# Will this change to a Trainium2 kernel pass its check?

The kernel runs 3 model parts in a row (dino, conformer, roberta) on the 8 cores of one Trainium2 chip. It is written with Tile and Bass and kept as a source tree under src/, which a build step joins into one file. The check builds it, runs it in the instruction-level simulator with the race detector on, and compares the outputs with a reference. The source before the change passes.

## The change

~~~diff
--- a/src/conformer/mlp.py
+++ b/src/conformer/mlp.py
@@ -114,12 +114,12 @@
             return self.down_matmuls(accs[i], 0, lo, n, first=False, last=False)
         c.stream.hold(multiply(0))
         multiply(1)
-        add(0, 3, 1)
-        self.moments.count(accs[0])
+        for i in (0, 1):
+            add(i, 3, 1)
+            self.moments.count(accs[i])
         save(0)
         multiply(2)
-        for i in (1, 2):
-            add(i, 3, 1)
-            self.moments.count(accs[i])
+        add(2, 3, 1)
+        self.moments.count(accs[2])
         return lambda: save(1, 2)
 
--- a/src/conformer/mlp_1.py
+++ b/src/conformer/mlp_1.py
@@ -55,7 +55,7 @@
         c.prog.preload(ACTF.Sqrt)
         save_rest = mlp.down_own_whole("b_f1down", c.xs[0])
         c.f1down.end()
-        keep_warm(c, 6)
+        keep_warm(c, 5)
         c.m = mlp.moments.finish(SQRT)
         save_rest()
         c.stream.upto(c.wv, depth=STEADY)
~~~

## Review

The change reorders add and moments.count around save(0) and multiply(2) in src/conformer/mlp.py and lowers keep_warm from 6 to 5 in src/conformer/mlp_1.py. What do the accs tiles look like in the unchanged mlp.py?

~~~text
$ cat -n src/conformer/mlp.py | sed -n '1,80p'
1	from src.common.matmul import Columns, accumulate, activate, add_rows, bank_slices
2	from src.common.names import ACTF, ALU, BF16, P
3	from src.common.order import Done, HandOff, Waits, fill_and_empty
4	from src.conformer.config import NT, QT, SLOTS
5	from src.conformer.norm import moments
6	from src.conformer.traffic import send_part
7	COLS = ((0, 512), (512, 320), (832, 192))
8	class Mlp:
9	    def __init__(self, c, name, up, down, bias):
10	        self.c, self.nc, self.name, self.up, self.down, self.bias, self.h = c, c.nc, name, up, down, bias, c.h
11	        self.hid = [c.ph.tile([P, QT, P], BF16, f"{name}_hid{j}") for j in range(SLOTS)]
12	    def hidden(self, j, banks, per=4):
13	        w_of, h_of = (lambda k, m: self.up(k, m * P, P)), (lambda k: self.h[j][:, k, :])
14	        return Columns(self.nc, bank_slices(banks, P, per), per, w_of, h_of, NT)
15	    def up_begin(self, j):
16	        return self.hidden(j, [self.c.acc2(f"{self.name}_up{j}")])
17	    def up_slot(self, j, between):
18	        sums = self.hidden(j, [self.c.acc(f"{self.name}_up{j}{half}") for half in range(2)])
19	        sums.whole(*range(0, 4))
20	        between()
21	        sums.whole(*range(4, 8))
22	        self.silu(j, sums)
23	    def silu(self, j, sums, tiles=range(QT)):
24	        pairs = [(m, (self.hid[j][:, m, :], sums.dst[m])) for m in tiles]
25	        return activate(self.nc, ACTF.Silu, pairs, lambda m: self.c.vec(self.bias, m))
26	    def up_slots_alone(self, slots):
27	        c = self.c
28	        accs = [c.acc2(f"{self.name}_up{j}") for j in slots[:2]]
29	        def group(j, sums, m):
30	            tiles = range(m, m + 4)
31	            return (lambda: sums.whole(*tiles)), (lambda: self.silu(j, sums, tiles)), [self.hid[j]] if m else []
32	        groups = [group(j, sums, m) for j, sums in self.hidden_of(slots, accs) for m in (0, 4)]
33	        read = [*self.up.tiles(), *(self.h[j] for j in slots)]
34	        fill_and_empty(c, f"{self.name}_up", groups, 4, read, [*accs, c.vec.block_of(self.bias).cols])
35	    def hidden_of(self, slots, accs):
36	        return [(j, self.hidden(j, [accs[i % 2]])) for i, j in enumerate(slots)]
37	    def down_matmuls(self, out, j, lo, n, **ends):
38	        hid_of, w_of = (lambda k: self.hid[j][:, k, :]), (lambda k: self.down(k, lo, n))
39	        return accumulate(self.nc, out, hid_of, w_of, range(QT), **ends)
40	    def down_others(self, sent, beside=None):
41	        c, nc = self.c, self.nc
42	        order = (2, 3, 1)
43	        parts = {j: [c.ph.tile([P, 512], BF16, f"{self.name}_part{j}{half}") for half in range(2)] for j in order}
44	        accs = [[c.acc(f"{self.name}_dn{i}{half}") for half in range(2)] for i in range(2)]
45	        pe, engines, copies = Waits(nc.tensor), (nc.vector, nc.scalar), (nc.vector.tensor_copy, nc.scalar.copy)
46	        hands = [HandOff(c.counters, name, pe, Waits(e)) for name, e in zip(("up", "side"), engines)]
47	        done = Done()
48	        with c.tc.tile_critical(name=f"{self.name}_down", done=done):
49	            for i, j in enumerate(order):
50	                for half, (hand, copy) in enumerate(zip(hands, copies)):
51	                    acc, part = accs[i % 2][half][:], parts[j][half]
52	                    hand.run(lambda: self.down_matmuls(acc, j, half * 512, 512), lambda: copy(part[:], acc), ahead=2)
53	                    done.at(hand.emptied, hand.n, part)
54	                    if beside and not half and i < 2:
55	                        beside()
56	            for half, hand in enumerate(hands):
57	                done.at(hand.filled, 3, *self.down.tiles(), *(self.hid[j] for j in order))
58	                done.at(hand.emptied, 3, accs[0][half], accs[1][half])
59	            if beside:
60	                done.at(hands[0].emptied, 3, c.diag, c.consts.ident, c.vec.block_of("taps").cols)
61	        for j in order:
62	            for half in range(2):
63	                send_part(c, self.name, j, half, parts[j][half][:], sent)
64	        self.parts = [t[:] for pair in parts.values() for t in pair]
65	    def join_parts(self, into, of):
66	        to, part = (self.c.part[j][:].rearrange("p a b -> p (a b)") for j in (into, of))
67	        self.nc.vector.tensor_tensor(to, to, part, op=ALU.add)
68	    def own_accs(self):
69	        self.moments = moments(self.c, len(COLS))
70	        for i, (_, n) in enumerate(COLS):
71	            yield self.c.acc(f"{self.name}_own{i}")[:, 0:n]
72	    def part(self, j, lo, n):
73	        half, at = divmod(lo, 512)
74	        return self.c.part[j][:, half, at : at + n]
75	    def split_pre(self):
76	        c, cols = self.c, slice(*COLS[0])
77	        self.nc.scalar.copy(c.x_hi[:, cols], c.pre[:, cols])
78	        self.nc.vector.tensor_tensor(c.x_lo[:, cols], c.pre[:, cols], c.x_hi[:, cols], op=ALU.subtract)
79	    def down_own(self, *slots):
80	        c, nc = self.c, self.nc
~~~

Lines 68-71 show one c.acc tile per COLS entry, and one moments object with three COLS entries; the reordered code lies further down. How do multiply, add and save of down_own_whole order their engines, and is there a critical section around them?

~~~text
$ cat -n src/conformer/mlp.py | sed -n '79,130p'
79	    def down_own(self, *slots):
80	        c, nc = self.c, self.nc
81	        accs = list(self.own_accs())
82	        def finish(i, *slots):
83	            lo, n = COLS[i]
84	            for j in slots:
85	                add_rows(nc, accs[i], c.consts.half_ident[:], self.part(j, lo, n), last=j == slots[-1])
86	            if i == 0:
87	                return self.moments.count(accs[0])
88	            x, pre = c.x[:, lo : lo + n], c.pre[:, lo : lo + n]
89	            nc.vector.tensor_tensor(x, accs[i], pre, op=ALU.add)
90	            self.moments.count(x)
91	        for i in (0, 1):
92	            self.down_matmuls(accs[i], 0, *COLS[i], last=False)
93	        for part in (c.x_hi, c.x_lo):
94	            add_rows(nc, accs[0], c.consts.ident[:], part[:, 0 : COLS[0][1]])
95	        finish(0, *slots)
96	        finish(1, *slots)
97	        self.down_matmuls(accs[2], 0, *COLS[2], last=False)
98	        finish(2, *slots)
99	        return lambda cols: accs[0][:, cols] if cols.stop <= COLS[0][1] else c.x[:, cols]
100	    def down_own_whole(self, bias, base):
101	        c, nc = self.c, self.nc
102	        accs = list(self.own_accs())
103	        def add(i, *slots):
104	            for j in slots:
105	                add_rows(nc, accs[i], c.consts.half_ident[:], self.part(j, *COLS[i]), last=j == 1)
106	        def save(*groups):
107	            for i in groups:
108	                lo, n = COLS[i]
109	                nc.scalar.copy(c.x[:, lo : lo + n], accs[i])
110	        def multiply(i):
111	            lo, n = COLS[i]
112	            c.along.spread(bias, accs[i], lo, last=False, half=True)
113	            add_rows(nc, accs[i], c.consts.ident[:], base[:, lo : lo + n])
114	            return self.down_matmuls(accs[i], 0, lo, n, first=False, last=False)
115	        c.stream.hold(multiply(0))
116	        multiply(1)
117	        add(0, 3, 1)
118	        self.moments.count(accs[0])
119	        save(0)
120	        multiply(2)
121	        for i in (1, 2):
122	            add(i, 3, 1)
123	            self.moments.count(accs[i])
124	        return lambda: save(1, 2)
~~~

The change also lowers keep_warm from 6 to 5 in src/conformer/mlp_1.py at line 58. What stands ahead of and behind this call, and which tiles and streams are released around it?

~~~text
$ cat -n src/conformer/mlp_1.py | sed -n '1,80p'
1	from src.common.names import ACTF, ALU, BF16, P
2	from src.common.norm import SQRT
3	from src.common.stream import EASY, STEADY
4	from src.conformer.config import D, NT, TAPS
5	from src.conformer.mlp import Mlp
6	from src.conformer.norm import keep_warm, turn_of
7	def slot_turn(c, j, m):
8	    turn = turn_of(c, f"x{j}", m, "g_f1", "b_f1", lambda k: c.h[j][:, k, :])
9	    turn.normalize(slice(0, D), c.xs[j][:])
10	    return turn
11	def mlp_1(c, own_turn, beside):
12	    nc = c.nc
13	    with c.areas["mlp"] as c.ph:
14	        c.turn_block(0)
15	        mlp = c.mlp = Mlp(c, "f1", c.f1up, c.f1down, "b_f1up")
16	        c.stream.upto(c.wo.loads[3], behind=own_turn.moments.last, depth=STEADY)
17	        beside()
18	        c.diag = c.areas["taps"].tile([P, TAPS * NT, P], BF16, "diag")
19	        turns = {0: own_turn}
20	        def normed(j, m):
21	            turns[j] = slot_turn(c, j, m)
22	        def turned(j, act=True):
23	            for k in (0, 4):
24	                turns[j].turn(range(k, k + 4))
25	            for k in range(NT):
26	                turns[j].read(k, act and k >= 4)
27	        own, partner = mlp.up_begin(0), mlp.up_begin(1)
28	        turned(0)
29	        own.by_k(0, 1, 2, 3)
30	        normed(1, c.inputs.finish(1))
31	        turned(1)
32	        normed(2, c.inputs.finish(2))
33	        for sums, k in ((partner, 0), (partner, 1), (partner, 2), (own, 4), (partner, 3), (own, 5), (partner, 4)):
34	            sums.by_k(k)
35	        third = c.inputs.finish(3)
36	        turned(2)
37	        for sums, k in ((own, 6), (partner, 5), (own, 7), (partner, 6), (partner, 7)):
38	            sums.by_k(k)
39	        normed(3, third)
40	        c.turn_block(2)
41	        c.prog.preload(ACTF.Silu)
42	        mlp.silu(0, own)
43	        mlp.silu(1, partner)
44	        c.double_rotary()
45	        mlp.up_slot(2, lambda: turned(3, act=False))
46	        c.turn_vectors()
47	        c.along.make_half_selectors(c.areas["parameters"])
48	        nc.vector.tensor_scalar(mlp.hid[0][:], mlp.hid[0][:], 0.5, None, ALU.mult)
49	        mlp.up_slots_alone((3,))
50	        c.f1up.end()
51	        c.stream.upto(c.wo, depth=EASY)
52	        c.more_taps(30)
53	        mlp.down_others("p_sent", lambda: c.more_taps(21))
54	        mlp.join_parts(3, 2)
55	        c.prog.preload(ACTF.Sqrt)
56	        save_rest = mlp.down_own_whole("b_f1down", c.xs[0])
57	        c.f1down.end()
58	        keep_warm(c, 6)
59	        c.m = mlp.moments.finish(SQRT)
60	        save_rest()
61	        c.stream.upto(c.wv, depth=STEADY)
62	        c.exchange.sent("p_sent", mlp.parts, block=True)
63	    c.x_in.lease.end()
~~~

In place of lines 115-124, the change keeps count order 0, 1, 2 and moves add(1) with its count ahead of save(0) and multiply(2). Open hazards: PE order against arriving parts, accumulation groups sharing a PSUM bank, and keep_warm matmuls. What does keep_warm, imported from src/conformer/norm.py, write?

~~~text
$ cat -n src/conformer/norm.py | sed -n '1,60p'
1	from src.common.matmul import add_rows
2	from src.common.names import ACTF, ALU, BF16, P
3	from src.common.norm import SQRT, Moments
4	from src.common.turns import Turn
5	from src.conformer.config import D, EPS
6	def moments(c, chunks=2, at_once=2):
7	    return Moments(c.prog, c.areas["work"], chunks, EPS, at_once=at_once)
8	class InputMoments:
9	    def __init__(self, c):
10	        self.c, self.of = c, [moments(c, at_once=len(c.xs)) for _ in c.xs]
11	    def count(self, i, *slots):
12	        for j in slots:
13	            self.of[j].count(self.c.xs[j][:].rearrange("p (s a b) -> p a s b", s=2, a=2)[:, i])
14	    def finish(self, j):
15	        self.count(1, j)
16	        return self.of[j].finish(SQRT)
17	def turn_of(c, name, m, gain, shift, dst_of, func=ACTF.Identity):
18	    rows = c.areas["rows"].tile([P, D], BF16, f"rows_{name}", tag="rows")
19	    affine = lambda k: (c.vec(gain, k), c.vec(shift, k))
20	    return Turn(c.prog, rows, m, lambda n: c.acc(f"turned_{name}", BF16), dst_of, affine, func=func)
21	def split(c):
22	    c.nc.scalar.copy(c.x_hi[:], c.x[:])
23	    return lambda: c.nc.vector.tensor_tensor(c.x_lo[:], c.x[:], c.x_hi[:], op=ALU.subtract)
24	class ResidualSums:
25	    def __init__(self, c, lhs_of, w_of, bias, groups, bank_of):
26	        self.c, self.lhs_of, self.w_of, self.bias, self.groups, self.bank_of = c, lhs_of, w_of, bias, groups, bank_of
27	        self.accs, self.moments = [], moments(c, len(groups))
28	    def begin(self, i):
29	        c, (lo, n) = self.c, self.groups[i]
30	        self.accs.append(self.bank_of(i)[:, 0:n])
31	        c.along.spread(self.bias, self.accs[i], lo, last=False)
32	        for part in (c.x_hi, c.x_lo):
33	            add_rows(c.nc, self.accs[i], c.consts.ident[:], part[:, lo : lo + n])
34	    def mm(self, i, k, last=False):
35	        lo, n = self.groups[i]
36	        return self.c.nc.tensor.matmul(self.accs[i], self.lhs_of(k), self.w_of(k, lo, n), start=False, stop=last)
37	    def all_mm(self, k, last=False):
38	        return [self.mm(i, k, last) for i in range(len(self.accs))][0]
39	    def count(self, i):
40	        return self.moments.count(self.accs[i])
41	    def save(self, *groups):
42	        cols = [slice(lo, lo + n) for lo, n in self.groups]
43	        return [self.c.nc.scalar.copy(self.c.x[:, cols[i]], self.accs[i]) for i in groups]
44	def keep_warm(c, n):
45	    return c.prog.warm(n, c.acc("warm")[:])
~~~

down_own_whole uses accumulate and add_rows, imported from src/common/matmul.py. Which start and stop flags do they set, and do they touch anything besides the accumulator?

~~~text
$ cat -n src/common/matmul.py | sed -n '1,80p'
1	from src.common.names import ACTF, ALU, P
2	def accumulate(nc, out, lhs_of, rhs_of, ks, first=True, last=True, **how):
3	    for i, k in enumerate(ks):
4	        mm = nc.tensor.matmul(out, lhs_of(k), rhs_of(k), start=first and i == 0, stop=last and i == len(ks) - 1, **how)
5	    return mm
6	def add_rows(nc, out, ident, rows, first=False, last=False):
7	    return nc.tensor.matmul(out, ident, rows, start=first, stop=last)
8	def warm(nc, zeros, acc, n):
9	    last = None
10	    for _ in range(n):
11	        last = nc.tensor.matmul(acc, zeros[:, 0:P], zeros[:, 0 : acc.shape[1]], start=True, stop=True)
12	    return last
13	def bank_slices(tiles, n, per):
14	    out = []
15	    for t in tiles:
16	        for bank in range(t.shape[1] // 512):
17	            out += [t[:, bank * 512 + i * n : bank * 512 + (i + 1) * n] for i in range(per)]
18	    return out
19	class Columns:
20	    def __init__(self, nc, dst, per, w_of, h_of, kt):
21	        self.nc, self.dst, self.per, self.w_of, self.h_of, self.kt = nc, dst, per, w_of, h_of, kt
22	    def by_k(self, *ks):
23	        for k in ks:
24	            for j, out in enumerate(self.dst):
25	                ends = dict(start=k == 0 and j % self.per == 0, stop=k == self.kt - 1)
26	                mm = self.nc.tensor.matmul(out, self.w_of(k, j), self.h_of(k), skip_group_check=True, **ends)
27	        return mm
28	    def rest(self, ks, js):
29	        for j in js:
30	            w_of = lambda k: self.w_of(k, j)
31	            mm = accumulate(self.nc, self.dst[j], w_of, self.h_of, ks, first=False, skip_group_check=True)
32	        return mm
33	    def whole(self, *js):
34	        for j in js or range(len(self.dst)):
35	            mm = accumulate(self.nc, self.dst[j], lambda k: self.w_of(k, j), self.h_of, range(self.kt))
36	        return mm
37	def turn_tiles(nc, dst_of, src_of, ident, ks):
38	    for k in ks:
39	        last = nc.tensor.transpose(dst_of(k), src_of(k), ident)
40	    return last
41	def copy(nc, out, in_, on_act):
42	    return nc.scalar.copy(out, in_) if on_act else nc.vector.tensor_copy(out, in_)
43	def add_bias(nc, out, in_, bias, on_act):
44	    if on_act:
45	        return nc.scalar.activation(out, in_, ACTF.Identity, bias=bias)
46	    return nc.vector.tensor_scalar(out, in_, bias, None, ALU.add)
47	def activate(nc, func, pairs, bias_of):
48	    for j, (out, in_) in pairs:
49	        last = nc.scalar.activation(out, in_, func, bias=bias_of(j))
50	    return last
51	def scale_and_shift(nc, out, in_, gain, shift, on_act, func=ACTF.Identity):
52	    if on_act:
53	        return nc.scalar.activation(out, in_, func, bias=shift, scale=gain)
54	    assert func == ACTF.Identity
55	    return nc.vector.tensor_scalar(out, in_, gain, shift, ALU.mult, ALU.add)
~~~

add_rows takes its start and stop flags from the caller, and accumulate derives them from the caller's first and last; they write to out alone. warm runs n matmuls that start and stop alone, so its count changes no flag. keep_warm takes a fresh c.acc tile. Where is acc set on the conformer's c, and how large is its area?

~~~text
$ grep -rnE 'acc2? *=|acc2?\b.*lambda|def __getattr__|banks=|Area\(|half_ident|def warm|def acc|turn_block|\bacc\b' src/conformer
src/conformer/norm.py:20:    return Turn(c.prog, rows, m, lambda n: c.acc(f"turned_{name}", BF16), dst_of, affine, func=func)
src/conformer/norm.py:45:    return c.prog.warm(n, c.acc("warm")[:])
src/conformer/mlp_1.py:14:        c.turn_block(0)
src/conformer/mlp_1.py:40:        c.turn_block(2)
src/conformer/mlp.py:18:        sums = self.hidden(j, [self.c.acc(f"{self.name}_up{j}{half}") for half in range(2)])
src/conformer/mlp.py:44:        accs = [[c.acc(f"{self.name}_dn{i}{half}") for half in range(2)] for i in range(2)]
src/conformer/mlp.py:51:                    acc, part = accs[i % 2][half][:], parts[j][half]
src/conformer/mlp.py:52:                    hand.run(lambda: self.down_matmuls(acc, j, half * 512, 512), lambda: copy(part[:], acc), ahead=2)
src/conformer/mlp.py:71:            yield self.c.acc(f"{self.name}_own{i}")[:, 0:n]
src/conformer/mlp.py:85:                add_rows(nc, accs[i], c.consts.half_ident[:], self.part(j, lo, n), last=j == slots[-1])
src/conformer/mlp.py:105:                add_rows(nc, accs[i], c.consts.half_ident[:], self.part(j, *COLS[i]), last=j == 1)
src/conformer/project.py:18:        turned = c.acc(f"{self.tag}rot{heads}")[:, 0 : n * P]
src/conformer/project.py:35:        acc = Columns(nc, bank_slices([c.acc(f"qacc{lo}")], P, n), n, lambda k, h: c.wq(k, (lo + h) * P, P), h_of, NT)
src/conformer/project.py:36:        acc.whole()
src/conformer/project.py:37:        second_raw.append(second.read(lo, acc.dst, second_raw.pop() if i == 3 else None))
src/conformer/project.py:48:        acc = c.acc(f"vacc{lo}")[:, 0:512]
src/conformer/project.py:50:        accumulate(nc, acc, h_of, w_of, range(at), last=False)
src/conformer/project.py:52:        accumulate(nc, acc, h_of, w_of, range(at, NT), first=False)
src/conformer/project.py:53:        nc.scalar.copy(v_send[:, lo : lo + 512], acc)
src/conformer/mlp_2.py:43:            bank = c.acc(f"{name}{lo}")[:]
src/conformer/plan.py:10:    Area("parameters", 9, whole=True),
src/conformer/plan.py:11:    Area("keep", 35, whole=True),
src/conformer/plan.py:12:    Area("work", 2, whole=True),
src/conformer/plan.py:13:    Area("rows", 4, bufs=2),
src/conformer/plan.py:14:    Area("taps", 18),
src/conformer/plan.py:15:    Area("mlp", 20),
src/conformer/plan.py:16:    Area("attention", 36),
src/conformer/plan.py:17:    Area("conv", 9),
src/conformer/plan.py:18:    Area("singles", banks=4, bufs=4),
src/conformer/plan.py:19:    Area("doubles", banks=4, bufs=2),
src/conformer/plan.py:29:        self.lease = prog.arena.areas("conformer", Area("x_in", 2 * SLOTS))["x_in"]
src/conformer/plan.py:69:    def acc(self, name, dtype=F32):
src/conformer/plan.py:71:    def acc2(self, name):
src/conformer/plan.py:81:    def turn_block(self, i):
src/conformer/plan.py:82:        self.vec.make(i, self.acc(f"rowsT{i}", BF16), self.consts.ident, self.areas["parameters"])
src/conformer/plan.py:89:        turned = self.acc("rotT", BF16)
src/conformer/plan.py:101:        self.turn_block(1)
src/conformer/conv.py:13:    acc = [c.acc2("pw01")] if outer else [c.acc(f"pw{pairs[0]}g"), c.acc(f"pw{pairs[0]}v")]
src/conformer/conv.py:15:    dst = bank_slices(acc, P, per)
src/conformer/conv.py:64:        accs = [c.acc2("cv0"), c.acc("cv1"), c.acc("cv2")]
(45 lines in all)
~~~

The parts go out through send_part, imported from src/conformer/traffic.py. Which transfers fill c.part for the reads in add(0), add(1) and add(2)?

~~~text
$ cat -n src/conformer/traffic.py | sed -n '1,60p'
1	from src.common.exchange import HALF, Transfer
2	from src.common.home import HOME_SENT
3	from src.common.names import CORES, P, tile_of
4	from src.conformer.config import HALO_TILES, HANDED
5	_PARTS = tuple(f"p{j}{half}" for j in (1, 2, 3) for half in range(2))
6	QUERY_STEPS = ((0,), (1,), (2, 3), (4, 5, 6, 7))
7	EARLY = (
8	    *(f"f1_{t}" for t in _PARTS), ("p_sent", "q_sent", "mix_sent"), *(f"q{i}" for i in range(len(QUERY_STEPS))),
9	    "k", "v", *(f"mix{s}" for s in range(1, CORES)),
10	)
11	LATE = (
12	    *(f"f2_h{j}" for j in (1, 2, 3)), *(f"f2_{t}" for t in _PARTS), *(f"halo{g}" for g in range(len(HALO_TILES))),
13	    *(f"x{i}" for i in range(len(HANDED))),
14	)
15	def open_early(c):
16	    recv = [t[:] for t in (c.q_recv, c.k_recv, c.v_recv, c.mix_recv, *c.part.values())]
17	    c.exchange.open(recv, EARLY)
18	def open_late(c, next_x, next_recv, again, own):
19	    recv = [t[:] for t in (*c.halo_recv, *c.h[1:], *c.part.values())]
20	    both = [*zip(LATE, again), *LATE[len(again) :]]
21	    c.exchange.open([*recv, next_x[:, 1, :], *next_recv, c.home.landed], [*both, "sent", HOME_SENT, "out", *own])
22	def slot(j):
23	    return (j + 1) % CORES
24	def share_tokens(c):
25	    c.exchange.go(*(Transfer.across(f"f2_h{j}", j, (c.h[j][:], c.h[0][:]), sent="sent") for j in (1, 2, 3)))
26	def send_part(c, name, j, half, src, sent):
27	    c.exchange.go(Transfer.across(f"{name}_p{j}{half}", j, (c.part[j][:, half, :], src), sent=sent))
28	def all_to_all(c, name, dst, src):
29	    c.exchange.all_to_all(name, dst, src, "R p S n -> S p R n")
30	def send_queries(c, src):
31	    def group(i, steps):
32	        to = lambda rank, j: (rank - slot(j)) % CORES
33	        sends = lambda rank: [(to(rank, j), c.q_recv[:, slot(j), :], src[:, to(rank, j), :]) for j in steps]
34	        return Transfer(f"q{i}", sends, engines=HALF, sent="q_sent")
35	    c.exchange.go(*(group(i, steps) for i, steps in enumerate(QUERY_STEPS)))
36	def send_mix(c, j, src):
37	    s = CORES - j
38	    sends = lambda rank: [((rank + j) % CORES, c.mix_recv[:, s, :], src)]
39	    c.exchange.go(Transfer(f"mix{s}", sends, engines=HALF, sent="mix_sent"))
40	def send_halo(c, g):
41	    recv, src, shape = c.halo_recv[g], c.edges[g], c.edges[g].shape
42	    zeros = c.consts.zeros[:, 0 : shape[2] * shape[3]].rearrange("p (a b) -> p a b", b=shape[3])
43	    def sends(rank):
44	        left, right, tile = src[:, 0, :, :], src[:, 1, :, :], tile_of(rank)
45	        first, last = tile == 0, tile == CORES - 1
46	        to_left = (rank, recv[:, 0, :, :], zeros) if first else (tile_of(tile - 1), recv[:, 1, :, :], left)
47	        to_right = (rank, recv[:, 1, :, :], zeros) if last else (tile_of(tile + 1), recv[:, 0, :, :], right)
48	        return [to_left, to_right]
49	    c.exchange.go(Transfer(f"halo{g}", sends, acquire=[recv[:]], engines=HALF, sent="sent"))
50	def hand_over(c, next_x, i):
51	    cols = slice(*HANDED[i])
52	    c.exchange.go(Transfer.across(f"x{i}", 1, (next_x[:, 1, cols], next_x[:, 0, cols]), sent=HOME_SENT))
53	def send_home(c, next_x):
54	    rows = lambda rank: slice(P * tile_of(rank), P * (tile_of(rank) + 1))
55	    home = lambda landed, rank: [(0, landed[rows(rank), :], next_x[:, 0, :])]
56	    c.exchange.go(c.home.transfer("out", home))
~~~

acc and acc2 are defined in src/conformer/plan.py at lines 69 and 71 over areas of four banks each, with four and two buffers. Does the ring of singles let the fourth tile, warm, share a bank with own0 to own2?

~~~text
$ cat -n src/conformer/plan.py | sed -n '24,103p'
24	    ("b_q", "b_k", "b_v", "g_a", "b_a", "g_c", "b_c", "b_pw1", "g_dw", "b_dw"),
25	    ("b_f1up", "g_f2", "b_f2", "b_f2up", "taps"),
26	)
27	class Input:
28	    def __init__(self, prog):
29	        self.lease = prog.arena.areas("conformer", Area("x_in", 2 * SLOTS))["x_in"]
30	        self.tiles = [self.lease.tile([P, D], BF16, f"x_{j}") for j in range(SLOTS)]
31	class Conformer(Layer):
32	    def __init__(self, prog, ins, out, x_in):
33	        super().__init__(prog, "conformer", AREAS, ins, out)
34	        self.x_in, self.xs = x_in, x_in.tiles
35	        self.diagonals = 0
36	        self.plan_loads()
37	    def plan_loads(self):
38	        w = lambda name, per: weight(name, self.ins[name], per)
39	        self.f1up, self.f1down, self.wk, self.wq = w("w_f1up", 1), w("w_f1down", 2), w("w_k", 2), w("w_q", 2)
40	        self.wv, self.wp1, self.wp2, self.f2up, self.f2down = (
41	            w("w_v", 2), w("w_pw1", 1), w("w_pw2", 2), w("w_f2up", 1), w("w_f2down", 2)
42	        )
43	        head = lambda s: self.ins["w_o"][bass.ds((self.prog.rank + s) % CORES * P, P), :]
44	        slots = [Load(f"w_o{s}", [P, 1, D], lambda t, s=s: [(t[:, 0], head(s))]) for s in range(CORES)]
45	        self.wo = Weight("w_o", slots, 1)
46	        late = (self.wo, self.wv, self.wp1, self.wp2, self.f2up, self.f2down)
47	        vectors = self._vectors()
48	        self.last_vector = vectors[-1]
49	        self.stream.plan(self.f1up, *vectors, self.f1down, self.wk, self.wq, *late)
50	    def _vectors(self):
51	        ins, area = self.ins, self.areas["parameters"]
52	        self.vec = ColumnBlocks(self.nc, ins, *((names, P) for names in VECTOR_BLOCKS))
53	        self.along = RowVectors(self.nc, {n: ins[n] for n in ALONG_FREE})
54	        rot = self.rot_in = area.tile([P, 2, 64], BF16, "rot_in")
55	        rotary = fill("rotary", rot, *((rot[:, i, :], ins[n][:, :]) for i, n in enumerate(("cos", "sin"))))
56	        return [*self.vec.loads(area), rotary, self.along.load(area)]
57	    def place(self):
58	        keep = self.areas["keep"]
59	        self.h = [keep.tile([P, NT, P], BF16, f"h{j}") for j in range(SLOTS)]
60	        self.part = {j: keep.tile([P, 2, 512], BF16, f"part{j}") for j in (1, 2, 3)}
61	        self.q_recv, self.k_recv, self.v_recv, self.mix_recv = (
62	            keep.tile([P, CORES, P], BF16, f"{t}_recv") for t in ("q", "k", "v", "mix")
63	        )
64	        self.x = keep.tile([P, D], F32, "x")
65	        self.x_hi, self.x_lo = (keep.tile([P, D], BF16, f"x_{part}") for part in ("hi", "lo"))
66	        self.pre = keep.tile([P, D], F32, "pre")
67	        sides = lambda name: [keep.tile([P, 2, b - a, HALO], BF16, f"{name}{a}") for a, b in HALO_TILES]
68	        self.halo_recv, self.edges = sides("halo_recv"), sides("edge")
69	    def acc(self, name, dtype=F32):
70	        return self.areas["singles"].tile([P, 512 if dtype == F32 else 1024], dtype, name, tag="single")
71	    def acc2(self, name):
72	        return self.areas["doubles"].tile([P, 1024], F32, name, tag="double")
73	    def make_constants(self):
74	        self.consts.more()
75	        self.consts.epsilon(EPS)
76	        self.swap = self.areas["parameters"].tile([P, P], BF16, "swap")
77	        self.nc.gpsimd.memset(self.swap[:], 0.0)
78	        for base in (-64, 64):
79	            ones_at(self.nc, self.swap[:], base, [[-1, P]])
80	        self.along.make_selectors(self.areas["parameters"])
81	    def turn_block(self, i):
82	        self.vec.make(i, self.acc(f"rowsT{i}", BF16), self.consts.ident, self.areas["parameters"])
83	    def double_rotary(self):
84	        self.rot_twice = self.areas["parameters"].tile([P, 2, 2, 64], BF16, "rot_twice")
85	        self.nc.vector.tensor_copy(self.rot_twice[:], self.rot_in[:].unsqueeze(2).broadcast_to([P, 2, 2, 64]))
86	    def turn_rotary(self):
87	        nc = self.nc
88	        self.cosT, self.sinT = (self.areas["parameters"].tile([P, P], BF16, n) for n in ("cosT", "sinT"))
89	        turned = self.acc("rotT", BF16)
90	        for i in range(2):
91	            both = self.rot_twice[:, i, :, :].rearrange("p a b -> p (a b)")
92	            nc.tensor.transpose(turned[:, i * P : (i + 1) * P], both, self.consts.ident[:])
93	        nc.vector.tensor_copy(self.cosT[:], turned[:, 0:P])
94	        nc.vector.tensor_scalar(self.sinT[0:64, :], turned[0:64, P : 2 * P], -1.0, None, ALU.mult)
95	        nc.vector.tensor_copy(self.sinT[64:P, :], turned[64:P, P : 2 * P])
96	    def scaled(self, name, first, factor, out_name):
97	        out = self.areas["parameters"].tile([P, NT], F32, out_name)
98	        self.nc.vector.tensor_scalar(out[:], self.vec(name, first, NT), factor, None, ALU.mult)
99	        return out
100	    def turn_vectors(self):
101	        self.turn_block(1)
102	        self.turn_rotary()
103	        self.neg_bq = self.scaled("b_q", 0, -Q_SCALE, "neg_bq")
~~~

The change leaves the order in which own0 to own2 and warm are taken from the four singles as it was. src/conformer/traffic.py sends the parts half by half through c.exchange.go, and imports Transfer from src/common/exchange.py. How do go and sent wait for part arrival and p_sent?

~~~text
$ cat -n src/common/exchange.py | sed -n '68,135p'
68	        for arm in self.tc.SwitchCoreId(list(engines), n=NODE):
69	            yield arm, arm.logical % CORES
70	    def go(self, *transfers, announce=True):
71	        uneven = [t for t in transfers if announce and len(set(t.counts)) > 1]
72	        for arm, rank in self.arms(ENG.Pool):
73	            for t in transfers:
74	                for copy in t.table[rank]:
75	                    self._send(arm, *copy, t)
76	            for t in uneven:
77	                if t.counts[rank]:
78	                    self.cc.wait_entry_barrier(synchronizes=[])
79	                    self._arrival(t, t.counts[rank])
80	        for t in transfers:
81	            if t.sent:
82	                left = self.leaving.setdefault(t.sent, [0] * CORES)
83	                for rank in range(CORES):
84	                    left[rank] += t.leaving(rank)
85	            if announce and t not in uneven:
86	                self._arrival(t, t.counts[0])
87	    def _send(self, arm, to, dst, src, engines, transfer):
88	        pa = core_of_rank(arm, to)
89	        self.cc.remote_dma(
90	            dst,
91	            src,
92	            remote_sem=self.sems[transfer.sem],
93	            pid=pa.pnc,
94	            routing_id=pa.rid,
95	            dma_engine_mask=engine_mask(arm, to) & engines,
96	            local_sem=self.sems[transfer.sent] if transfer.sent else None,
97	        )
98	    def _arrival(self, transfer, count):
99	        self.cc.wait_inc(self.sems[transfer.sem], count, acquire=transfer.acquire)
100	    def arrived(self, *transfers):
101	        counts = [sum(t.counts[rank] for t in transfers) for rank in range(CORES)]
102	        assert len({t.sem for t in transfers}) == 1 and len(set(counts)) == 1, counts
103	        self._arrival(transfers[0], counts[0])
104	    def sent(self, name, srcs, block=False):
105	        counts = self.leaving.pop(name)
106	        wait = lambda n: self.cc.wait_inc(self.sems[name], n, acquire_for_writing=srcs, block_collective=block)
107	        if len(set(counts)) == 1:
108	            return wait(counts[0])
109	        for _, rank in self.arms(ENG.Pool):
110	            if counts[rank]:
111	                wait(counts[rank])
112	    def all_to_all(self, sem, dst, src, pattern):
113	        inc = self.cc.remote_dma_broadcast_einops(dst, src, remote_sem=self.sems[sem], rearrange=pattern)
114	        self.cc.wait_inc(self.sems[sem], inc, acquire=[dst])
~~~

The exchange uses one semaphore per part half, waited on by acquire tile. Does src/ fix instruction order with manual_schedule or another TileContext setting, and who uses the shared counts?

~~~text
$ grep -rnE 'manual_schedule|TileContext|high_priority|tile_set|HandOff\(|fill_and_empty\(|tile_critical|sem_clear|counters\.count|bufs_auto|auto_bufs' src
src/dino/attention.py:17:        self.k, count = k, k.counters.count
src/dino/attention.py:93:    with k.tc.tile_critical(name="attention", done=done):
src/schedule.py:26:        with tc.manual_schedule():
src/common/stream.py:76:        with self.tc.tile_critical(name=load.name, done={(sem, 16 * len(copies)): [load.tile]}) as section:
src/common/order.py:41:        self.filled, self.emptied = (counters.count(n) for n in HAND_OFFS[name])
src/common/order.py:54:def fill_and_empty(layer, name, groups, ahead, read, touched):
src/common/order.py:56:    hand, done = HandOff(layer.counters, "up", Waits(nc.tensor), Waits(nc.scalar)), Done()
src/common/order.py:57:    with layer.tc.tile_critical(name=name, done=done):
src/roberta/ffn.py:52:        fill_and_empty(k, f"up_{self.layer}_{X}_{chunks[0]}", groups, nb, read, touched)
src/conformer/mlp.py:34:        fill_and_empty(c, f"{self.name}_up", groups, 4, read, [*accs, c.vec.block_of(self.bias).cols])
src/conformer/mlp.py:46:        hands = [HandOff(c.counters, name, pe, Waits(e)) for name, e in zip(("up", "side"), engines)]
src/conformer/mlp.py:48:        with c.tc.tile_critical(name=f"{self.name}_down", done=done):
~~~

src/schedule.py line 26 opens manual_schedule. What does src/schedule.py place after mlp_1, and what does manual_schedule enclose?

~~~text
$ cat -n src/schedule.py | sed -n '15,80p'
15	from src.dino.ln2 import oproj_ln2_gate_up
16	from src.dino.plan import Dino
17	from src.dino.start import ln1_and_qk
18	from src.dino.traffic import arrived, open_attention, open_mlp
19	from src.roberta.plan import Roberta
20	from src.roberta.stages import layers
21	from src.roberta.start import prepare
22	from src.roberta.traffic import AGAIN, OWN
23	def run(tc, ins, outs):
24	    with contextlib.ExitStack() as stack:
25	        schedule = Schedule(Program(tc, stack), ins, outs)
26	        with tc.manual_schedule():
27	            schedule.run_dino()
28	            schedule.run_conformer()
29	            schedule.run_roberta()
30	class Schedule:
31	    def __init__(self, prog, ins, outs):
32	        self.prog, self.ins, self.outs = prog, ins, outs
33	        self.stream, self.backlog = prog.stream, prog.backlog
34	    def run_dino(self):
35	        k = self.dino = Dino(self.prog, self.ins[0], self.outs[0])
36	        k.place_attention()
37	        open_attention(k)
38	        ln1_and_qk(k)
39	        attend(k)
40	        k.place_mlp()
41	        x_in = Input(self.prog)
42	        open_mlp(k, x_in.tiles)
43	        oproj_ln2_gate_up(k)
44	        self.prog.read_sides(self.prog.nc.scalar)
45	        rest_of_hidden(k)
46	        self.conformer = Conformer(self.prog, self.ins[1], self.outs[1], x_in)
47	        self.conformer.place()
48	        self.conformer.make_constants()
49	        self.stream.upto(self.conformer.f1up, depth=BRISK)
50	        self.stream.upto(self.conformer.last_vector, depth=EASY)
51	        mlp_down(k, self.beside_down)
52	    def beside_down(self, i):
53	        c = self.conformer
54	        if i == 5:
55	            self.prog.preload(ACTF.Sqrt)
56	        elif i == 7:
57	            c.inputs = InputMoments(c)
58	            arrived(self.dino, 0)
59	            c.inputs.count(0, 0, 1)
60	        elif i == 8:
61	            c.inputs.count(0, 2, 3)
62	        elif i == 10:
63	            arrived(self.dino, 2)
64	            self.own_turn = slot_turn(c, 0, c.inputs.finish(0))
65	    def run_conformer(self):
66	        c = self.conformer
67	        self.backlog.add(self.dino.home)
68	        open_early(c)
69	        mlp_1(c, self.own_turn, lambda: self.backlog.run(3))
70	        attention(c, lambda: self.backlog.run(3))
71	        self.roberta = Roberta(self.prog, self.ins[2], self.outs[2])
72	        recv = [*(t[:] for t in self.roberta.recv), self.roberta.landing[:], self.roberta.home.landed]
73	        open_late(c, self.roberta.x_in, recv, AGAIN, OWN)
74	        convolution(c)
75	        mlp_2(c, self.roberta.x_in, self.beside_mlp_2)
76	        self.backlog.add(c.home)
77	    def beside_mlp_2(self, what):
78	        if what == "up":
79	            self.stream.upto(self.roberta.w[0, "w_q"], depth=EASY)
80	            prepare(self.roberta)
~~~

src/schedule.py lines 26-29 put the whole of run_dino, run_conformer and run_roberta inside manual_schedule. What do docs say of the order under manual_schedule and of done counts?

~~~text
$ grep -rnE 'manual_schedule|done=|tile_critical\(' docs
(library or docs, not printed)
~~~

The Tile page says that inside a manual_schedule region opened without engines=, as here, each engine issues in written order while Tile adds the data waits, and done values count from a section's entry, so sections may share a semaphore. That leaves one question for the check: does the moved add(1) and count, with five warm matmuls, run clean and give equal outputs?

## Verdict

1. The change puts add(1) and count(accs[1]) before save(0) and multiply(2), and runs five warm matmuls instead of six. src/schedule.py line 26 fixes written order per engine; Tile still adds data waits.
2. Values: each accumulator keeps spread, base rows, down matmuls, parts 3 and 1 (stop at j == 1). The count order stays 0, 1, 2, and save(0), save(1, 2) cover the three groups.
3. Banks: plan.py line 69 takes own0 to own2 and warm under one tag of four singles, requested in unchanged order. Warm matmuls start and stop alone (matmul.py line 11).
4. Deadlock: the tensor queue now waits for the second half of part 1 before multiply(2); the wait for the join into part 3 stood ahead of multiply(2) already, through add(0). The sends and the join are written earlier, at mlp_1.py lines 53-54, and nothing read makes them wait for multiply(2). This risk weighs most; it is closed on those lines.
5. Semaphores: parts have separate names per half (traffic.py line 5). Values in done= count from section entry, and the moved code marks no count. hold still gets multiply(0).
6. Reuse of f1down and mlp bytes: Tile likely orders it by address; its source for that was not read, so this stays open with little weight.

Forecast: passes.

## The check

~~~text
tile_stack_dino_conformer_roberta.py: 47 modules, 3704 lines
Relative error of output 0 in the simulator: 2.993e-03
Relative error of output 1 in the simulator: 4.729e-03
Relative error of output 2 in the simulator: 6.872e-03
1 passed
~~~

## What the pass rests on

The changed kernel passed, and its relative errors stay below 0.007. Safety rests on the wait that gives add(1) the arrived second half of part 1. Where does lib/concourse/tile.py define wait_inc and say what acquire covers?

~~~text
$ grep -rnE 'def wait_inc|acquire_for_writing|acquire:|acquire=' lib/concourse/tile.py
(library or docs, not printed)
~~~

The grep found wait_inc at lib/concourse/tile.py line 727. What does an arrival with a shorter acquire leave unordered, and is a narrower acquire refused?

~~~text
$ cat -n lib/concourse/tile.py | sed -n '727,806p'
(library or docs, not printed)
~~~

The send of parts passes no acquire of its own in src/conformer/traffic.py, so Transfer takes the destinations. How does the page around lib/concourse/tile.py line 629 tie an arrival to the buffers named in acquire?

~~~text
$ cat -n lib/concourse/tile.py | sed -n '618,690p'
(library or docs, not printed)
~~~

By the docstring of wait_inc, this core's later accesses to the buffers named in acquire wait for the arrivals, among other effects that it lists, and those lines show no refusal of a different buffer. This patch lets the f1 arrival for slot 1, half 1 name mix_recv in place of its destination. Does the early add(1) then read ahead of the peer's write?

Transfer acquires its destination by default, so the tensor engine's read of part 1, half 1 in add(1) waits for the f1_p11 arrival. The change brings this read ahead of multiply(2), soon after add(0), and part 1 is sent last in the order 2, 3, 1. With mix_recv named for that arrival, nothing that was read orders add(1) after the peer's write. The kernel should fail with a data race between that remote write and the matmul read, or with a read of bytes not yet written.

~~~diff
--- a/src/conformer/traffic.py
+++ b/src/conformer/traffic.py
@@ -24,7 +24,8 @@
 def share_tokens(c):
     c.exchange.go(*(Transfer.across(f"f2_h{j}", j, (c.h[j][:], c.h[0][:]), sent="sent") for j in (1, 2, 3)))
 def send_part(c, name, j, half, src, sent):
-    c.exchange.go(Transfer.across(f"{name}_p{j}{half}", j, (c.part[j][:, half, :], src), sent=sent))
+    acquire = [c.mix_recv[:]] if (name, j, half) == ("f1", 1, 1) else None
+    c.exchange.go(Transfer.across(f"{name}_p{j}{half}", j, (c.part[j][:, half, :], src), sent=sent, acquire=acquire))
 def all_to_all(c, name, dst, src):
     c.exchange.all_to_all(name, dst, src, "R p S n -> S p R n")
 def send_queries(c, src):
~~~

The check should fail: the race detector likely names the tensor engine's read of part1 half 1 against the peer's remote write, or the read is reported as uninitialized because it runs before the arrival.

~~~text
tile_stack_dino_conformer_roberta.py: 47 modules, 3705 lines
E   concourse.bass_interp.WorkerRaceCondition: Worker process crashed during simulation: 1 (exit code 1), 2 (exit code 1), 3 (exit code 1), 4 (exit code 1), 5 (exit code 1), 6 (exit code 1), 7 (exit code 1), 8 (exit code 1)
E   Worker 1 raised bass_rust.RaceCondition: Multi-core race on part1_5738: prior op issued by core 1, current op issued by core 0 (detected on core 0)
E   READ(part1_5738) without proper synchronization with prior op WRITE(part1_5738) that updates collective_8_88 to 32, but this READ only waited on collective_8_88 >= 16.
E   Prior Instruction I-14545 :  PL RemoteDMAHostgenTriggerAnt wait:S[monotonic_255]>=R[Pool_monotonic_255_cnt] out=[dt.bfloat16@part1_5738_set+512:[[1024, 128], [1, 512]]] in=[dt.bfloat16@f1_part11_13770_set:[[512, 128], [1, 512]]] local_sem_update=SyncUpdate(sync_type='semaphore', id=128, ant_name='collective_13_88', update_mode='sem-add-imm', update_value=16, update_reg=None) dma_engine_masks=[65535] alu_ops=[0] n_srcs=[1] n_dsts=[1] dst_core_ids=[4] dst_routing_ids=[0] dst_write_sems=[123] dst_write_sem_names=['collective_8_88'] src_core_ids=[256] src_read_sems=[256] src_read_sem_names=['']  layer=timed_kernel
E   Current Instruction I-14699 :  PE Matmult out=[dt.float32@f1_own1_14673_set:[[512, 128], [1, 320]]] in=[dt.bfloat16@part1_5738_set+512:[[1024, 128], [1, 320]], dt.bfloat16@half_ident_5757_set:[[128, 128], [1, 128]]] start_tensor_calc=False stop_tensor_calc=True tile_size=(128, 128) tile_position=(0, 0) ldweights=False  update:S[PE_88]+=2 layer=timed_kernel
E   Prior WRITE AP: PhysicalAccessPattern(ap=[[1024, 128], [1, 512]], offset=512, dtype=dt.bfloat16, dynamic_ap_info=None, memref='part1_5738', memsetref='part1_5738_set', shape_register=None, bass_ap=None)
E   Current READ AP: PhysicalAccessPattern(ap=[[1024, 128], [1, 320]], offset=512, dtype=dt.bfloat16, dynamic_ap_info=None, memref='part1_5738', memsetref='part1_5738_set', shape_register=None, bass_ap=None)
E   Shadow view of prior WRITE:2517
E   Shadow view of current READ:2519
E   Prior Instruction Traceback:
E     File "test_sim_stack_dino_conformer_roberta.py", line 1161, in test_tile_stack_dino_conformer_roberta
E       _rtest()
E     File "test_sim_stack_dino_conformer_roberta.py", line 867, in test_tile_stack_dino_conformer_roberta
E       _ret = tile_stack_dino_conformer_roberta_kernel(tc, ins, outs)
E     File "src/main.py:10, in tile_stack_dino_conformer_roberta_kernel
E       schedule__run(tc, [of(layer) for layer in SPECS], outs)
E     File "src/schedule.py:28, in schedule__run
E       schedule.run_conformer()
E     File "src/schedule.py:69, in run_conformer
E       conformer_mlp_1__mlp_1(c, self.own_turn, lambda: self.backlog.run(3))
E     File "src/conformer/mlp_1.py:53, in conformer_mlp_1__mlp_1
E       mlp.down_others("p_sent", lambda: c.more_taps(21))
E     File "src/conformer/mlp.py:63, in down_others
E       conformer_traffic__send_part(c, self.name, j, half, parts[j][half][:], sent)
E     File "src/conformer/traffic.py:28, in conformer_traffic__send_part
E       c.exchange.go(common_exchange__Transfer.across(f"{name}_p{j}{half}", j, (c.part[j][:, half, :], src), sent=sent, acquire=acquire))
E     File "src/common/exchange.py:75, in go
E       self._send(arm, *copy, t)
E     File "src/common/exchange.py:89, in _send
E       self.cc.remote_dma(
E     File "concourse/tile.py", line 1128, in remote_dma
E   Current Instruction Traceback:
E     File "test_sim_stack_dino_conformer_roberta.py", line 1161, in test_tile_stack_dino_conformer_roberta
E       _rtest()
E     File "test_sim_stack_dino_conformer_roberta.py", line 867, in test_tile_stack_dino_conformer_roberta
E       _ret = tile_stack_dino_conformer_roberta_kernel(tc, ins, outs)
E     File "src/main.py:10, in tile_stack_dino_conformer_roberta_kernel
E       schedule__run(tc, [of(layer) for layer in SPECS], outs)
E     File "src/schedule.py:28, in schedule__run
...
E     File "src/common/matmul.py:7, in common_matmul__add_rows
E       return nc.tensor.matmul(out, ident, rows, start=first, stop=last)
E   caused by RuntimeError: in instruction I-14699: OpDebugInfo(OpDebugInfoData { op_name: None, tensorizer_id: None, filename: Some("tile_stack_dino_conformer_roberta.py"), lineno: Some(112), bass_funcname: Some("common_matmul__add_rows"), kernel_name: Some("test_tile_stack_dino_conformer_roberta:timed_kernel"), 
E   (The other workers' errors are in this exception's `raised`, and on stderr.)
1 failed
~~~

## Why

The moved add(1) in src/conformer/mlp.py reads half 1 of part1 on the tensor engine, bytes that a peer writes. The wait for the f1_p11 arrival orders that read: src/common/exchange.py line 99 passes the transfer's acquire to wait_inc, and the changed kernel passed while send_part named none of its own. With mix_recv named for f1_p11 instead, the check raised RaceCondition: the peer's write updates collective_8_88 to 32, but the matmul into f1_own1 had only waited for 16. The runs do not isolate the new place of add(1), since this acquire was not replaced in the source before the change, nor do they test banks or the five warm matmuls separately. In these runs the kernel passed with send_part naming no acquire, and the changed kernel's add(1) raced on part1 once the f1_p11 arrival named mix_recv.

Read before the verdict: src/conformer/mlp.py:1-80, src/conformer/mlp.py:79-130, src/conformer/mlp_1.py:1-80, src/conformer/norm.py:1-60, src/common/matmul.py:1-80, src/conformer/traffic.py:1-60, src/conformer/plan.py:24-103, src/common/exchange.py:68-135, src/schedule.py:15-80.
